# Will this change to a Trainium2 kernel pass its check?

The kernel runs 3 model parts in a row (retnet, t5enc, opt) on the 8 cores of one Trainium2 chip. It is written with Tile and Bass and kept as a source tree under src/, which a build step joins into one file. The check builds it, runs it in the instruction-level simulator with the race detector on, and compares the outputs with a reference. The source before the change passes.

## The change

~~~diff
--- a/src/common/vectors.py
+++ b/src/common/vectors.py
@@ -3,11 +3,11 @@
 class Vectors:
     def __init__(self, env, groups):
         self.env, self.at, self.tiles, self.bf16, self.rows, self.groups = env, {}, [], [], [], groups
-    def load(self):
+    def load(self, queue):
         raw, n, g = self.env.tile("vector_rows", [P, P], BF), 0, len(self.rows)
         for names, view in self.groups[g]:
             count = view.shape[0] // len(names)
-            self.env.nc.scalar.dma_start(out=raw[n : n + view.shape[0], :], in_=view)
+            queue.dma_start(out=raw[n : n + view.shape[0], :], in_=view)
             for name in names:
                 self.at[name] = g, n
                 n += count
--- a/src/retnet/layer.py
+++ b/src/retnet/layer.py
@@ -8,21 +8,19 @@
     def __init__(self, env):
         self.env = env
         self.rows = {config.CHUNKS[0]: inputs.load_blocks(env, config.CHUNKS[0])}
-        env.vectors.load()
+        env.vectors.load(env.nc.scalar)
         self.angle_rows = tables.load_angles(env)
         env.stream.start()
         env.vectors.turn()
         self.angles, self.fade, self.core = None, None, None
         self.keys, self.values, self.mixed = [], [], set()
     def prepare(self):
-        env = self.env
-        self.angles = tables.angles(env, self.angle_rows)
-        self.core = env.nc.gpsimd.partition_id()
-        self.fade = tables.fade(env)
-        env.consts.more(env)
+        self.core = self.env.nc.gpsimd.partition_id()
+        self.fade = tables.fade(self.env)
+        self.env.consts.more(self.env)
     def more_vectors(self):
         for _ in self.env.vectors.groups[1:]:
-            self.env.vectors.load()
+            self.env.vectors.load(self.env.nc.gpsimd)
         yield 20_000
         for _ in self.env.vectors.groups[1:]:
             self.env.vectors.turn()
@@ -33,10 +31,11 @@
         yield lambda: len(self.keys) == c.index
         rows = self.rows.get(c) or inputs.load_blocks(env, c)
         scale = yield from inputs.turn(env, h, c, rows)
+        self.angles = self.angles or tables.angles(env, self.angle_rows)
+        cos, sin = tables.scaled_angles(env, self.angles[c], stats.along_rows(env, scale, c), c)
+        q, k, val, gate = yield from qkvg.run(env, h, scale, cos, sin, c)
         if self.fade is None:
             self.prepare()
-        cos, sin = tables.scaled_angles(env, self.angles[c], stats.along_rows(env, scale, c), c)
-        q, k, val, gate = yield from qkvg.run(env, h, scale, cos, sin, c)
         self.keys.append(k)
         self.values.append(val)
         res = inputs.own_features(env, c, self.core)
~~~

## Review

The diff moves tables.angles, partition_id, fade and consts.more inside src/retnet/layer.py. This look reads the whole of that file: which steps run between inputs.turn and the first use of self.core and self.fade?

~~~text
$ cat -n src/retnet/layer.py | sed -n '1,80p'
1	from src.common import output, project, residual, stats
2	from src.common.dims import J, P
3	from src.common.env import BF
4	from src.common.exchange import Place
5	from src.common.weave import Soon
6	from src.retnet import config, inputs, mlp, qkvg, retention, tables
7	class Layer:
8	    def __init__(self, env):
9	        self.env = env
10	        self.rows = {config.CHUNKS[0]: inputs.load_blocks(env, config.CHUNKS[0])}
11	        env.vectors.load()
12	        self.angle_rows = tables.load_angles(env)
13	        env.stream.start()
14	        env.vectors.turn()
15	        self.angles, self.fade, self.core = None, None, None
16	        self.keys, self.values, self.mixed = [], [], set()
17	    def prepare(self):
18	        env = self.env
19	        self.angles = tables.angles(env, self.angle_rows)
20	        self.core = env.nc.gpsimd.partition_id()
21	        self.fade = tables.fade(env)
22	        env.consts.more(env)
23	    def more_vectors(self):
24	        for _ in self.env.vectors.groups[1:]:
25	            self.env.vectors.load()
26	        yield 20_000
27	        for _ in self.env.vectors.groups[1:]:
28	            self.env.vectors.turn()
29	            yield 0
30	    def line(self, c, hand_over):
31	        env, place = self.env, Place(c, c.index, c.index)
32	        h = env.exchange.feature_view(place)
33	        yield lambda: len(self.keys) == c.index
34	        rows = self.rows.get(c) or inputs.load_blocks(env, c)
35	        scale = yield from inputs.turn(env, h, c, rows)
36	        if self.fade is None:
37	            self.prepare()
38	        cos, sin = tables.scaled_angles(env, self.angles[c], stats.along_rows(env, scale, c), c)
39	        q, k, val, gate = yield from qkvg.run(env, h, scale, cos, sin, c)
40	        self.keys.append(k)
41	        self.values.append(val)
42	        res = inputs.own_features(env, c, self.core)
43	        mix = yield from retention.run(env, q, self.keys, self.values, gate, self.fade, c)
44	        self.mixed.add(c)
45	        yield from project.partial(env, "ret.o", [mix[:, e, :] for e in range(config.KV_TILES)], 2, place, c)
46	        scale = yield from residual.add_and_send(env, place, res, res, "ret.g_m", config.EPS, c)
47	        yield from mlp.run(env, h, scale, place, c)
48	        yield Soon(project.arrival(c))
49	        out = env.tile(f"out_{c.index}", [P, J, c.size], BF)
50	        for j in range(J):
51	            project.add(env, out[:, j, :], res[:, j, :], project.collect(env, place, j))
52	        hand_over(out)
53	        yield 40_000
54	        yield from output.deliver(env, out, c, 0, 20_000)
~~~

Lines 33 to 43 show qkvg.run between inputs.turn and the first use of core and fade; what runs beside them was not shown. From tables.angles and tables.fade in the diff: which tiles, engines, queues and shared constants does src/retnet/tables.py use in each function?

~~~text
$ cat -n src/retnet/tables.py | sed -n '1,75p'
1	from src.common.dims import P
2	from src.common.env import ACT, ALU, BF, F32
3	from src.common.evac import copy
4	from src.common.transpose import transpose_blocks
5	from src.retnet import config
6	from concourse import mybir
7	BLOCKS = config.TOKENS // P
8	def load_angles(env):
9	    out = []
10	    for name in ("retnet_cos", "retnet_sin"):
11	        out.append(env.tile("trig_rows", [P, BLOCKS, P], BF))
12	        env.nc.scalar.dma_start(out=out[-1][:], in_=env.ins[name].rearrange("(b p) f -> p b f", p=P))
13	    return out
14	def angles(env, loaded):
15	    out = {c: [] for c in config.CHUNKS}
16	    for rows in loaded:
17	        for c in config.CHUNKS:
18	            turned = transpose_blocks(env, "wide", [rows[:, b.start // P, :] for b in c.blocks])
19	            tile = env.tile(f"ret_angles_{c.index}", [P, c.size], BF)
20	            copy(env, tile[:].rearrange("p (b q) -> p b q", q=P), turned)
21	            out[c].append(tile)
22	    return out
23	def scaled_angles(env, tables, along, chunk):
24	    out = []
25	    for name, table in zip(("ret_cos", "ret_sin"), tables):
26	        tile = env.tile(f"{name}_{chunk.index}", [P, chunk.size], F32)
27	        env.nc.vector.tensor_tensor(tile[:], table[:], along, ALU.mult)
28	        out.append(tile)
29	    return out
30	def fade(env):
31	    nc = env.nc
32	    decay = env.tile("ret_bn", [P, 1], BF)
33	    nc.gpsimd.dma_start(out=decay[:], in_=env.ins["retnet_log_decay"][0:1].partition_broadcast(P))
34	    decay32 = env.tile("ret_bn", [P, 1], F32)
35	    nc.vector.tensor_copy(decay32[:], decay[:])
36	    gap = env.tile("fade_gap", [P, config.TOKENS], mybir.dt.int32)
37	    nc.gpsimd.iota(gap[:], pattern=[[1, config.TOKENS]], base=0, channel_multiplier=-1)
38	    out = env.tile("ret_fade", [P, config.TOKENS], F32)
39	    nc.vector.tensor_scalar(out[:], gap[:], 0.0, None, ALU.max)
40	    nc.scalar.activation(out[:], out[:], ACT.Exp, scale=decay32[:])
41	    nc.vector.tensor_scalar(out[:], out[:], config.KEY_SCALE, None, ALU.mult)
42	    nc.gpsimd.affine_select(
43	        out[:], out[:], pattern=[[1, config.TOKENS]], compare_op=ALU.is_ge, fill=0.0, base=0, channel_multiplier=-1
44	    )
45	    return out
~~~

Lines 30 to 45 show fade writing ret_bn twice, fade_gap and ret_fade on gpsimd, vector and scalar; lines 9 to 22 show trig_rows and ret_angles. From these names and the vector_rows of the diff: where in src/ is each placed, and where are consts.more, the core id and the users of the vectors?

~~~text
$ grep -rnE 'fade_gap|ret_fade|ret_bn|trig_rows|ret_angles|vector_rows|consts\.more|def more|more_vectors|partition_id|vectors\.' src
src/retnet/headnorm.py:13:        sums = self.env.tile("ret_bn", [P, 6], F32)
src/retnet/layer.py:11:        env.vectors.load()
src/retnet/layer.py:14:        env.vectors.turn()
src/retnet/layer.py:20:        self.core = env.nc.gpsimd.partition_id()
src/retnet/layer.py:22:        env.consts.more(env)
src/retnet/layer.py:23:    def more_vectors(self):
src/retnet/layer.py:24:        for _ in self.env.vectors.groups[1:]:
src/retnet/layer.py:25:            self.env.vectors.load()
src/retnet/layer.py:27:        for _ in self.env.vectors.groups[1:]:
src/retnet/layer.py:28:            self.env.vectors.turn()
src/retnet/inputs.py:25:            gain = env.vectors.columns("ret.g_a", k, HALF).unsqueeze(2).broadcast_to([P, HALF, P])
src/retnet/tables.py:11:        out.append(env.tile("trig_rows", [P, BLOCKS, P], BF))
src/retnet/tables.py:19:            tile = env.tile(f"ret_angles_{c.index}", [P, c.size], BF)
src/retnet/tables.py:32:    decay = env.tile("ret_bn", [P, 1], BF)
src/retnet/tables.py:34:    decay32 = env.tile("ret_bn", [P, 1], F32)
src/retnet/tables.py:36:    gap = env.tile("fade_gap", [P, config.TOKENS], mybir.dt.int32)
src/retnet/tables.py:38:    out = env.tile("ret_fade", [P, config.TOKENS], F32)
src/retnet/plan.py:6:            [(f"ret_angles_{c}", 768, 2), (f"ret_cos_{c}", 1536, 1), (f"ret_sin_{c}", 1536, 1)],
src/retnet/plan.py:7:            [(f"ret_faded_{c}", blocks * 768, 1)],
src/retnet/plan.py:18:    Shared([*_line(0, 3), *_line(1, 6)], [("trig_rows", 1536, 2), ("fade_gap", 3072, 1)]),
src/retnet/plan.py:19:    ("ret_fade", 3072, 1),
src/retnet/plan.py:21:    ("ret_bn", 32, 4),
src/retnet/retention.py:11:    out = env.tile(f"ret_faded_{chunk.index}", [P, last, chunk.size], BF)
src/schedule.py:21:    groups = [named("opt", three), named("retnet", one), named("t5enc", two), [("vectors", first.more_vectors())]]
src/common/consts.py:13:    def more(self, env):
src/common/vectors.py:7:        raw, n, g = self.env.tile("vector_rows", [P, P], BF), 0, len(self.rows)
src/common/residual.py:8:    env.nc.vector.tensor_scalar(out[:], x, env.vectors.column(gain, j), None, ALU.mult)
src/layout.py:17:    ("vector_rows", 256, 2),
src/opt/norm.py:28:            self.send_sums(tiles + [env.vectors.exact(bias, j).broadcast_to(shape) for j in range(J)])
src/opt/layer.py:17:            self.folded[key] = norm.Folded(env, env.vectors.exact_columns(f"opt{i}.b_{which}", 16), tiles)
src/opt/layer.py:43:            project.add(self.env, after[:, j, :], stream.x[:, j, :], total, self.env.vectors.column(bias, j))
src/opt/layer.py:63:            total, bias = project.collect(env, stream.place, j), env.vectors.column(f"opt{i}.b_down", j)
src/opt/mlp.py:16:            folded.take(m, bank, n, env.vectors.column(f"opt{layer}.b_up", m))
src/opt/qkv.py:19:                folded.take(at + m, bank, n, env.vectors.column(f"opt{layer}.b_{name}", m))
src/opt/qkv.py:31:            folded.of(2 * heads.TILES + m, weight.columns(m), env.vectors.column(f"opt{layer}.b_v", m))
~~~

The grep answered where the tiles are placed: trig_rows and fade_gap stand in a Shared entry at src/retnet/plan.py line 18, ret_fade at 19, ret_bn at 21 with 4 slots. Which tiles of the lines 0 and 1 share bytes with trig_rows and fade_gap, at what offsets?

~~~text
$ cat -n src/retnet/plan.py | sed -n '1,40p'
1	from src.common.arena import Shared
2	from src.common.weights import by_columns, by_rows, rows
3	def _line(c, blocks):
4	    return [
5	        Shared(
6	            [(f"ret_angles_{c}", 768, 2), (f"ret_cos_{c}", 1536, 1), (f"ret_sin_{c}", 1536, 1)],
7	            [(f"ret_faded_{c}", blocks * 768, 1)],
8	            [(f"ret_mixT_{c}", 3072, 1)],
9	        ),
10	        (f"ret_q_{c}", 1536, 1),
11	        (f"ret_k_{c}", 1536, 1),
12	        (f"ret_val_{c}", 3072, 1),
13	        (f"ret_gate_{c}", 3072, 1),
14	        Shared([(f"ret_mix_{c}", 2048, 3)], [(f"ret_hid_{c}", 3072, 1)]),
15	        (f"ret_cols_{c}", 32, 4),
16	    ]
17	AREAS = [
18	    Shared([*_line(0, 3), *_line(1, 6)], [("trig_rows", 1536, 2), ("fade_gap", 3072, 1)]),
19	    ("ret_fade", 3072, 1),
20	    Shared([("ret_gated", 1024, 2)], [("ret_own", 512, 3)]),
21	    ("ret_bn", 32, 4),
22	    Shared([("ret_turn", 1536, 4)], [("x_junk", 4096, 1)]),
23	]
24	EARLY = [("x_rows", 4096, 3)]
25	def loads(ins):
26	    w = {k.removeprefix("retnet_w_"): v for k, v in ins.items() if k.startswith("retnet_w_")}
27	    return (
28	        by_columns("ret.q", w["q"], [256])
29	        + by_columns("ret.k", w["k"], [256])
30	        + by_rows("ret.v", w["v"], 8)
31	        + by_rows("ret.g", w["g"], 8)
32	        + by_rows("ret.o", w["o"], 2)
33	        + by_rows("ret.up", w["up"], 8)
34	        + by_rows("ret.down", w["down"], 2)
35	    )
36	def vectors(ins):
37	    return [(["ret.g_a"], rows(ins["retnet_g_a"])), (["ret.g_m"], rows(ins["retnet_g_m"]))]
~~~

The placement list at src/retnet/plan.py line 18 uses Shared, whose meaning is not yet shown. From that name: where is Shared defined and laid out?

~~~text
$ grep -rnE 'Shared|class .*Pool|tile_pool|def tile|addr|release|overlap' src
src/main.py:31:def tile_stack_retnet_t5enc_opt_kernel(tc, ins, outs):
src/retnet/plan.py:1:from src.common.arena import Shared
src/retnet/plan.py:5:        Shared(
src/retnet/plan.py:14:        Shared([(f"ret_mix_{c}", 2048, 3)], [(f"ret_hid_{c}", 3072, 1)]),
src/retnet/plan.py:18:    Shared([*_line(0, 3), *_line(1, 6)], [("trig_rows", 1536, 2), ("fade_gap", 3072, 1)]),
src/retnet/plan.py:20:    Shared([("ret_gated", 1024, 2)], [("ret_own", 512, 3)]),
src/retnet/plan.py:22:    Shared([("ret_turn", 1536, 4)], [("x_junk", 4096, 1)]),
src/common/arena.py:6:    def tile(self, shape, dtype, name):
src/common/arena.py:20:    def tile(self, area, shape, dtype, name=None):
src/common/arena.py:24:class Shared:
src/common/arena.py:30:        if isinstance(row, Shared):
src/common/env.py:16:    def tile(self, area, shape, dtype=BF, name=None):
src/common/linear.py:5:def tiles_by_feature(env, area, weight, moving, tiles, width, evacuate):
src/common/linear.py:12:def tiles_by_token(env, area, tokens, weight, width, blocks, evacuate):
~~~

Line 18 of src/retnet/plan.py lets the two lines share bytes with trig_rows and fade_gap, and the grep showed that Shared is at src/common/arena.py line 24; offsets were not shown. Where does each alternative begin?

~~~text
$ cat -n src/common/arena.py | sed -n '1,80p'
1	from concourse import mybir
2	from src.common.dims import BANK, P
3	class Area:
4	    def __init__(self, pool, base, slot, count):
5	        self.pool, self.base, self.slot, self.count, self.turn = pool, base, slot, count, 0
6	    def tile(self, shape, dtype, name):
7	        size = mybir.dt.size(dtype)
8	        for n in shape[1:]:
9	            size *= n
10	        assert size <= self.slot, (name, size, self.slot)
11	        at = self.base + self.turn % self.count * self.slot
12	        self.turn += 1
13	        return self.pool.tile(list(shape), dtype, name=name, offset=at)
14	class Arena:
15	    def __init__(self, tc, ctx, sbuf, banks):
16	        self.pool = pool = ctx.enter_context(tc.sbuf_pool(name="arena", bufs=1))
17	        psum = ctx.enter_context(tc.psum_pool(name="banks", bufs=1))
18	        self.sbuf = {k: Area(pool, *v) for k, v in sbuf.items()}
19	        self.banks = {k: Area(psum, first * BANK, width * BANK, n) for k, (first, width, n) in banks.items()}
20	    def tile(self, area, shape, dtype, name=None):
21	        return self.sbuf[area].tile(shape, dtype, name or area)
22	    def bank(self, area, shape=(P, 512), dtype=mybir.dt.float32, name=None):
23	        return self.banks[area].tile(shape, dtype, name or area)
24	class Shared:
25	    def __init__(self, *lists):
26	        self.lists = lists
27	def stack(base, *rows):
28	    out = {}
29	    for row in rows:
30	        if isinstance(row, Shared):
31	            stacks = [stack(base, *rows) for rows in row.lists]
32	            for areas, _ in stacks:
33	                out |= areas
34	            base = max(end for _, end in stacks)
35	            continue
36	        name, slot, count = row
37	        assert slot % 32 == 0, name
38	        out[name] = (base, slot, count)
39	        base += slot * count
40	    return out, base
~~~

Arena lines 27 to 40 start each alternative at the same base, each slot following the last; waits were not shown. Relative to that base, slots on plan lines 6, 10 and 18 put ret_sin_0 at 3072 to 4608, ret_q_0 at 4608 to 6144 and fade_gap at 3072 to 6144. How does the pool of the library treat a tile at a given offset over a live one?

~~~text
$ grep -rnE 'offset.*(overlap|None)|overlap|released|was_released|def tile\(|use.after|stale' lib/concourse/tile.py
(library or docs, not printed)
~~~

In lib/concourse/tile.py the grep pointed to the tile method at line 1581, to the overlap fields at lines 596 and 2147, and to release checks; it did not settle a live slot. What does the method at 1581 do: release the overlapped tile, wait for its reader, or raise?

~~~text
$ cat -n lib/concourse/tile.py | sed -n '1575,1654p'
(library or docs, not printed)
~~~

Lines 1581 to 1618 of lib/concourse/tile.py are a wrapper for single tiles without an offset argument, so they did not show the answer. The offset in arena line 13 goes to the pool's own method: what do docs/ say of tiles placed by offset over bytes of another tile?

~~~text
$ grep -rnE 'offset=|overlapping tile|overlapping (bytes|range)|same bytes|stale' docs
(library or docs, not printed)
~~~

Layer lines 38 to 43 take q from qkvg.run to retention.run, with prepare now between them. From those names and ret_q_0: which lines of src/ create ret_q, ret_k, ret_val, ret_gate, ret_mix and who reads q and fade?

~~~text
$ grep -rnE 'ret_(q|k|val|gate|mix|cols|own|turn|gated)|\bfade\b|\bq\b|CHUNKS =|TOKENS =|KV_TILES =' src/retnet
src/retnet/headnorm.py:8:        self.stats = env.tile(f"ret_cols_{chunk.index}", [P, blocks, 2], F32)
src/retnet/headnorm.py:9:        self.rstd = env.tile(f"ret_cols_{chunk.index}", [P, blocks], F32)
src/retnet/headnorm.py:16:        out = self.env.tile(f"ret_mix_{self.index}", [P, config.DV], F32)
src/retnet/headnorm.py:22:        out = self.env.tile("ret_gated", [P, config.DV], BF)
src/retnet/config.py:2:TOKENS = 768
src/retnet/config.py:3:CHUNKS = chunks(TOKENS, 384)
src/retnet/config.py:5:KV_TILES = DV // P
src/retnet/layer.py:15:        self.angles, self.fade, self.core = None, None, None
src/retnet/layer.py:21:        self.fade = tables.fade(env)
src/retnet/layer.py:36:        if self.fade is None:
src/retnet/layer.py:39:        q, k, val, gate = yield from qkvg.run(env, h, scale, cos, sin, c)
src/retnet/layer.py:43:        mix = yield from retention.run(env, q, self.keys, self.values, gate, self.fade, c)
src/retnet/inputs.py:19:    squares = env.tile(f"ret_cols_{chunk.index}", [P, len(blocks)], F32)
src/retnet/inputs.py:24:            turned = transpose_blocks(env, "wide", [rows[:, q * P : (q + 1) * P] for q in range(k, k + HALF)])
src/retnet/inputs.py:28:    scale = env.tile(f"ret_cols_{chunk.index}", [P, len(blocks)], F32)
src/retnet/inputs.py:35:        rows = env.tile("ret_own", [P, FS], BF)
src/retnet/tables.py:20:            copy(env, tile[:].rearrange("p (b q) -> p b q", q=P), turned)
src/retnet/tables.py:30:def fade(env):
src/retnet/mlp.py:13:        pre = env.tile("ret_turn", [P, n], F32)
src/retnet/plan.py:8:            [(f"ret_mixT_{c}", 3072, 1)],
src/retnet/plan.py:10:        (f"ret_q_{c}", 1536, 1),
src/retnet/plan.py:11:        (f"ret_k_{c}", 1536, 1),
src/retnet/plan.py:12:        (f"ret_val_{c}", 3072, 1),
src/retnet/plan.py:13:        (f"ret_gate_{c}", 3072, 1),
src/retnet/plan.py:14:        Shared([(f"ret_mix_{c}", 2048, 3)], [(f"ret_hid_{c}", 3072, 1)]),
src/retnet/plan.py:15:        (f"ret_cols_{c}", 32, 4),
src/retnet/plan.py:20:    Shared([("ret_gated", 1024, 2)], [("ret_own", 512, 3)]),
src/retnet/plan.py:22:    Shared([("ret_turn", 1536, 4)], [("x_junk", 4096, 1)]),
src/retnet/plan.py:28:        by_columns("ret.q", w["q"], [256])
src/retnet/retention.py:9:def faded_scores(env, q, keys, fade, chunk):
src/retnet/retention.py:17:        pairs = [(k[:, i, kb : kb + P], q[:, i, at : chunk.size]) for i in range(2)]
src/retnet/retention.py:21:            out[:, r, at : chunk.size], bank[:, 0:width], fade[:, gap : gap + width], ALU.mult
src/retnet/retention.py:25:def run(env, q, keys, values, gate, fade, chunk):
src/retnet/retention.py:26:    scores = yield from faded_scores(env, q, keys, fade, chunk)
src/retnet/retention.py:28:    out = env.tile(f"ret_mixT_{chunk.index}", [P, config.KV_TILES, chunk.size], BF)
src/retnet/retention.py:32:        bank = env.bank("ret_mix")
src/retnet/qkvg.py:18:        left, right = env.tile("ret_turn", [P, n], F32), env.tile("ret_turn", [P, n], F32)
src/retnet/qkvg.py:35:    q = yield from turned(env, "ret.q.0", "ret_q", h, cos, sin, chunk)
src/retnet/qkvg.py:36:    k = yield from turned(env, "ret.k.0", "ret_k", h, cos, sin, chunk)
src/retnet/qkvg.py:37:    val = yield from by_token(env, "ret.v", "ret_val", h, scale, ACT.Copy, chunk)
(42 lines in all)
~~~

docs/trainium-docs/programming-models/02-tile.md lines 48 to 66 explain overlapping offsets and name a deadlock case. config.py gives 768 tokens in chunks of 384; qkvg.py lines 35 to 37 make q, k and val before prepare. What happens to a tile with readers still to come when a later tile is written on its bytes?

~~~text
$ cat -n docs/trainium-docs/programming-models/02-tile.md | sed -n '46,68p'
(library or docs, not printed)
~~~

retention.py lines 17 and 21 read q, the keys and fade. From qkvg.run at layer line 39: are the q and k tiles wholly written on ret_q_0 and ret_k_0 before it returns, on which engines?

~~~text
$ cat -n src/retnet/qkvg.py | sed -n '1,45p'
1	from src.common.dims import KT, P
2	from src.common.env import ACT, ALU, BF, F32
3	from src.common.linear import accumulate, tiles_by_token
4	from src.common.weights import Rows
5	from src.retnet import config
6	def turned(env, name, area, h, cos, sin, chunk):
7	    nc, n = env.nc, chunk.size
8	    yield from env.stream.wait([name])
9	    weight = env.stream.get(name)
10	    banks = []
11	    for first in (0, 1):
12	        banks.append(env.bank("wide"))
13	        pairs = [(weight[:, k, first : config.DK : 2], h[:, k, :]) for k in range(KT)]
14	        accumulate(env, banks[-1][:, 0:n], pairs)
15	    even, odd = banks
16	    out = env.tile(f"{area}_{chunk.index}", [P, 2, n], BF)
17	    for i, (a, b, op) in enumerate(((even, odd, ALU.subtract), (odd, even, ALU.add))):
18	        left, right = env.tile("ret_turn", [P, n], F32), env.tile("ret_turn", [P, n], F32)
19	        nc.vector.tensor_tensor(left[:], a[:, 0:n], cos[:], ALU.mult)
20	        nc.vector.tensor_tensor(right[:], b[:, 0:n], sin[:], ALU.mult)
21	        nc.vector.tensor_tensor(out[:, i, :], left[:], right[:], op)
22	    env.stream.done(name)
23	    yield 0
24	    return out
25	def by_token(env, name, area, h, scale, func, chunk):
26	    weight = Rows(env.stream, name, KT, 8)
27	    out = env.tile(f"{area}_{chunk.index}", [P, len(chunk.blocks), config.DV], BF)
28	    def evacuate(i, block, bank):
29	        env.nc.scalar.activation(out[:, i, :], bank, func, scale=scale[:, i : i + 1])
30	    tokens = lambda block: [h[:, k, block.here] for k in range(KT)]
31	    yield from tiles_by_token(env, "lin", tokens, weight, config.DV, chunk.blocks, evacuate)
32	    env.stream.done(*weight.names)
33	    return out
34	def run(env, h, scale, cos, sin, chunk):
35	    q = yield from turned(env, "ret.q.0", "ret_q", h, cos, sin, chunk)
36	    k = yield from turned(env, "ret.k.0", "ret_k", h, cos, sin, chunk)
37	    val = yield from by_token(env, "ret.v", "ret_val", h, scale, ACT.Copy, chunk)
38	    gate = yield from by_token(env, "ret.g", "ret_gate", h, scale, ACT.Silu, chunk)
39	    return q, k, val, gate
~~~

The Tile page shows that a first write waits for the last use of earlier tiles on its bytes; qkvg lines 16 to 21 write ret_q_0 on vector before prepare. So fade_gap waits for reads of q. The bank count behind retention lines 17 to 21 was not read and stays open. Does the check find a cycle?

## Verdict

1. The change moves tables.fade from before scaled_angles to after qkvg.run in layer.py, and moves the later vector loads to the gpsimd queue.
2. Offsets relative to the shared base (plan.py lines 5 to 18, arena.py lines 27 to 40): angles 0 to 1536, ret_cos_0 to 3072, ret_sin_0 to 4608, ret_q_0 4608 to 6144. The two trig_rows slots together take 0 to 3072, and fade_gap takes 3072 to 6144.
3. Before, iota wrote fade_gap and tensor_scalar read it (tables.py lines 37 and 39) before ret_sin_0 and ret_q_0 were written; these waited for that read.
4. Now qkvg.py lines 16 to 21 write ret_q_0 first. The Tile rule makes iota wait for the last use of q, a matmul in faded_scores (retention.py line 17). The evacuation at line 21 multiplies by fade, which needs fade_gap. If score banks must be reused before the last q matmul, that matmul waits for an evacuation, which waits for fade, iota and q: a cycle. Tile adds the wait, so a silent overwrite of q is unlikely.
5. Open: the number of score banks was not read. Fewer than one for each score block is likely.
6. Open: the gpsimd queue for vector loads, the slots of vector_rows, partition_id and consts.more were not followed. They weigh less. Deadlock weighs most.

Forecast: deadlock.

## The check

~~~text
tile_stack_retnet_t5enc_opt.py: 48 modules, 1655 lines
E   concourse.bass_interp.DeadlockException: Deadlock detected!
E   Tile ret_o_1_779 (needed by I-16687, InstRemoteWaitInc from src/common/stream.py:80) is waiting for a slot of tag 'offset=151584 bytes=8192 bufs=1 align_bytes=32' of pool 'arena' (bufs=1); all of that tag's slots are held by ret_q_0_146.
E   Tile fade_gap_531 (needed by I-532, InstIota from src/retnet/tables.py:37) is waiting for a slot of tag 'offset=103072 bytes=3072 bufs=1 align_bytes=32' of pool 'arena' (bufs=1); live tiles on the bytes of that tag's free slots: ret_q_0_359.
E   If the tiles on a line above must be live at the same time, raise bufs= for their tag or give some of them another tag.
E   If tiles on the same bytes must be live at the same time, give one of them other bytes, for example with offset= or a larger ring window.
Core 0 deadlocked waiting for tile slot ret_o_1_779 (space=SB, bytes=1048576, tag=Some("offset=151584 bytes=8192 bufs=1 align_bytes=32_arena_95")) in I-16687
Core 0 deadlocked waiting for tile slot fade_gap_531 (space=SB, bytes=393216, tag=Some("offset=103072 bytes=3072 bufs=1 align_bytes=32_arena_95")) in I-532
(cores stuck: [0]; every core's waits and its program are in check.log)
1 failed
~~~

## Finding the cause

The check found a build cycle: fade_gap_531, needed by I-532 from tables.py line 37, waits for live ret_q_0_359. A second line names ret_q_0_146 and stream.py line 80. How many banks do faded_scores take and what reads q and fade there?

~~~text
$ cat -n src/retnet/retention.py | sed -n '1,45p'
1	from src.common.costs import EVACUATE
2	from src.common.dims import P
3	from src.common.env import ALU, BF
4	from src.common.evac import copy
5	from src.common.linear import accumulate
6	from src.common.transpose import transpose_blocks
7	from src.retnet import config
8	from src.retnet.headnorm import HeadNorm
9	def faded_scores(env, q, keys, fade, chunk):
10	    last = chunk.stop // P
11	    out = env.tile(f"ret_faded_{chunk.index}", [P, last, chunk.size], BF)
12	    for r in range(last):
13	        k, kb = keys[r * P // chunk.size], r * P % chunk.size
14	        first = max(chunk.start, r * P)
15	        at, width = first - chunk.start, chunk.stop - first
16	        bank = env.bank("ret_scores")
17	        pairs = [(k[:, i, kb : kb + P], q[:, i, at : chunk.size]) for i in range(2)]
18	        accumulate(env, bank[:, 0:width], pairs)
19	        gap = first - r * P
20	        env.nc.vector.tensor_tensor(
21	            out[:, r, at : chunk.size], bank[:, 0:width], fade[:, gap : gap + width], ALU.mult
22	        )
23	        yield 0
24	    return out
25	def run(env, q, keys, values, gate, fade, chunk):
26	    scores = yield from faded_scores(env, q, keys, fade, chunk)
27	    yield EVACUATE
28	    out = env.tile(f"ret_mixT_{chunk.index}", [P, config.KV_TILES, chunk.size], BF)
29	    blocks = chunk.blocks
30	    norm = HeadNorm(env, chunk)
31	    for i, b in enumerate(blocks):
32	        bank = env.bank("ret_mix")
33	        pairs = []
34	        for r in range(b.start // P + 1):
35	            pairs.append((scores[:, r, b.here], values[r // len(blocks)][:, r % len(blocks), :]))
36	        accumulate(env, bank[:], pairs)
37	        norm.take(i, bank[:], gate[:, i, :])
38	        yield 0
39	    norm.roots()
40	    yield 3 * EVACUATE
41	    for i, b in enumerate(blocks):
42	        gated = norm.gated(i)
43	        turned = transpose_blocks(env, "small", [gated[:, e * P : (e + 1) * P] for e in range(config.KV_TILES)])
44	        copy(env, out[:, :, b.here], turned)
45	        yield 0
~~~

This look follows the second line of the message, ret_o_1_779 waiting for ret_q_0_146 at src/common/stream.py line 80. Is ret_q_0_146 a weight tile of the stream, and what frees it?

~~~text
$ cat -n src/common/stream.py | sed -n '30,105p'
30	    def add(self, loads, low):
31	        for load in loads:
32	            assert load.name not in self.loads, load.name
33	            self.loads[load.name] = load
34	            self.lows[load.name] = low
35	            self.waiting.append(load)
36	    def find(self, load):
37	        low, size = self.lows[load.name], load.size
38	        if not self.live:
39	            return low
40	        head, tail = self.live[0].at, self.live[-1].at + self.live[-1].size
41	        if tail > head:
42	            if tail + size <= self.high:
43	                return tail
44	            return low if low + size <= head else None
45	        return tail if tail + size <= head else None
46	    def start(self):
47	        while self.issue():
48	            pass
49	    def pace(self):
50	        env = self.env
51	        if env.now < self.next or not (load := self.issue()):
52	            return
53	        self.next = max(self.next, env.now - PACE) + PACE * load.slow * load.size / MIB
54	        dep = mybir.DependencyInfo(mybir.DependencyClass.Sync, mybir.DependencyReason.DATA)
55	        env.tc.add_manual_dep(load.section, env.last.ins.name, dep, reason="pace of the loads")
56	    def hurry(self):
57	        self.env.now = max(self.env.now, self.next)
58	        before = self.next
59	        self.pace()
60	        return self.next != before
61	    def aside(self, load, place, when):
62	        self.asides.append((load, place, when))
63	    def issue(self):
64	        for entry in self.asides:
65	            load, place, when = entry
66	            if when():
67	                self.asides.remove(entry)
68	                load.tile = place()
69	                return self.begin(load)
70	        if not self.waiting or (at := self.find(self.waiting[0])) is None:
71	            return None
72	        load = self.waiting.pop(0)
73	        load.at = at
74	        self.live.append(load)
75	        load.tile = self.pool.tile(list(load.source.shape), BF, name=load.name.replace(".", "_"), offset=at)
76	        return self.begin(load)
77	    def begin(self, load):
78	        env, done = self.env, self.done_sems[self.begun % len(self.done_sems)]
79	        self.begun += 1
80	        with env.tc.tile_critical(name="load", done={(done, 16): [load.tile]}) as load.section:
81	            env.nc.sync.dma_start(out=load.tile[:], in_=load.source).then_inc(done, 16)
82	        return load
83	    def get(self, name):
84	        tile = self.loads[name].tile
85	        assert tile is not None, f"{name} is not loaded yet: a load before it is still in use"
86	        return tile
87	    def wait(self, names):
88	        ready = lambda: all(self.loads[n].tile is not None for n in names)
89	        if not ready():
90	            ready.__doc__ = f"loads {names}"
91	            yield ready
92	    def done(self, *names):
93	        for name in names:
94	            self.loads[name].uses -= 1
95	        while self.live and self.live[0].uses == 0:
96	            self.live.pop(0)
~~~

The prepare function still calls consts.more after the fade, and the verdict left it open. This look follows that name to src/common/consts.py: which tiles and engines does more use?

~~~text
$ cat -n src/common/consts.py | sed -n '1,40p'
1	from src.common.costs import WARM
2	from src.common.dims import P
3	from src.common.env import ALU, BF, F32
4	class Consts:
5	    def __init__(self, env):
6	        self.ident32, self.ident = self.ones_where(env, "ident", -1, 0)
7	        self.zeros = env.tile("zeros", [P, WARM], BF)
8	        env.nc.vector.memset(self.zeros[:], 0.0)
9	        self.ones = env.tile("ones", [P, P], BF)
10	        self.ones32 = env.tile("ones32", [P, P], F32)
11	        env.nc.vector.memset(self.ones[:], 1.0)
12	        env.nc.vector.memset(self.ones32[:], 1.0)
13	    def more(self, env):
14	        _, self.flip = self.ones_where(env, "flip", 1, 1 - P)
15	    def epsilons(self, env, values):
16	        self.eps = {}
17	        for value in values:
18	            self.eps[value] = env.tile("eps", [P, 1], F32)
19	            env.nc.vector.memset(self.eps[value][:], value)
20	    def ones_where(self, env, name, step, base):
21	        wide, out = env.tile(f"{name}32", [P, P], F32), env.tile(name, [P, P], BF)
22	        env.nc.vector.memset(wide[:], 0.0)
23	        env.nc.gpsimd.affine_select(
24	            wide[:], wide[:], pattern=[[step, P]], compare_op=ALU.not_equal, fill=1.0, base=base, channel_multiplier=1
25	        )
26	        env.nc.vector.tensor_copy(out[:], wide[:])
27	        return wide, out
~~~

plan.py line 22 holds ret_turn and x_junk, and line 14 holds ret_mix and ret_hid. Which lines of src/ create or name tiles on these areas?

~~~text
$ grep -rnE 'ret_turn|x_junk|ret_mix_|ret_hid_|fade_gap|x_rows|ret_own|ret_gated|"banks|ret_scores|"wide"' src
src/retnet/headnorm.py:16:        out = self.env.tile(f"ret_mix_{self.index}", [P, config.DV], F32)
src/retnet/headnorm.py:22:        out = self.env.tile("ret_gated", [P, config.DV], BF)
src/retnet/inputs.py:13:        rows = env.tile("x_rows", [P, x.shape[1]], BF)
src/retnet/inputs.py:21:        junk = env.tile("x_junk", [P, rows.shape[1]], BF)
src/retnet/inputs.py:24:            turned = transpose_blocks(env, "wide", [rows[:, q * P : (q + 1) * P] for q in range(k, k + HALF)])
src/retnet/inputs.py:35:        rows = env.tile("ret_own", [P, FS], BF)
src/retnet/tables.py:18:            turned = transpose_blocks(env, "wide", [rows[:, b.start // P, :] for b in c.blocks])
src/retnet/tables.py:36:    gap = env.tile("fade_gap", [P, config.TOKENS], mybir.dt.int32)
src/retnet/mlp.py:11:    hidden = env.tile(f"ret_hid_{chunk.index}", [P, config.HIDDEN_TILES, n], BF)
src/retnet/mlp.py:13:        pre = env.tile("ret_turn", [P, n], F32)
src/retnet/plan.py:14:        Shared([(f"ret_mix_{c}", 2048, 3)], [(f"ret_hid_{c}", 3072, 1)]),
src/retnet/plan.py:18:    Shared([*_line(0, 3), *_line(1, 6)], [("trig_rows", 1536, 2), ("fade_gap", 3072, 1)]),
src/retnet/plan.py:20:    Shared([("ret_gated", 1024, 2)], [("ret_own", 512, 3)]),
src/retnet/plan.py:22:    Shared([("ret_turn", 1536, 4)], [("x_junk", 4096, 1)]),
src/retnet/plan.py:24:EARLY = [("x_rows", 4096, 3)]
src/retnet/retention.py:16:        bank = env.bank("ret_scores")
src/retnet/qkvg.py:12:        banks.append(env.bank("wide"))
src/retnet/qkvg.py:18:        left, right = env.tile("ret_turn", [P, n], F32), env.tile("ret_turn", [P, n], F32)
src/common/arena.py:17:        psum = ctx.enter_context(tc.psum_pool(name="banks", bufs=1))
src/common/project.py:16:            env, "wide", weight, moving, range(j, J * CORES, J), n,
src/common/project.py:30:    bank = env.bank("wide")
src/layout.py:66:    "wide": (2, 1, 4),
src/layout.py:67:    "ret_scores": (2, 1, 2),
~~~

The grep and lines 9 to 24 show two ret_scores banks for three score blocks of chunk 0, so the third block's q matmuls need a bank the fade must free. src/layout.py lines 66 and 67 list the banks of wide and ret_scores. Where are ret_turn, flip and vector_rows placed, and what else lies there?

~~~text
$ cat -n src/layout.py | sed -n '1,80p'
1	from src.common.arena import stack
2	from src.opt import plan as opt
3	from src.opt.config import EPS as OPT_EPS
4	from src.retnet import plan as retnet
5	from src.t5enc import plan as t5enc
6	from src.t5enc.config import EPS as T5_EPS
7	LIMIT = 212_800
8	EPSILONS = (T5_EPS, OPT_EPS)
9	_COMMON = [
10	    ("zeros", 1024, 1),
11	    ("ones", 256, 1),
12	    ("ones32", 512, 1),
13	    ("ident", 256, 1),
14	    ("ident32", 512, 1),
15	    ("flip", 256, 1),
16	    ("flip32", 512, 1),
17	    ("vector_rows", 256, 2),
18	    ("vectors_0", 96, 1),
19	    ("vectors_1", 256, 1),
20	    ("vectors_2", 256, 1),
21	    ("exact_0", 64, 1),
22	    ("exact_1", 128, 1),
23	    ("exact_2", 128, 1),
24	    ("eps", 32, 2),
25	    ("dev_rows_0", 768, 1),
26	    ("dev_rows_2", 768, 1),
27	    ("stat_rows_0", 1536, 1),
28	    ("stat_rows_1", 1536, 1),
29	    ("stat_rows_2", 1536, 1),
30	    ("stat_row", 1536, 2),
31	    ("square_0", 1536, 1),
32	    ("square_1", 1536, 1),
33	    ("root", 64, 6),
34	    ("column_0", 32, 1),
35	    ("column_1", 32, 1),
36	    ("top", 32, 16),
37	    ("diag", 512, 2),
38	    ("scale_0", 1536, 1),
39	    ("scale_1", 1536, 1),
40	    ("send_0", 768, 2),
41	    ("send_1", 768, 2),
42	    ("send_2", 384, 2),
43	    ("rows_out_0", 512, 3),
44	    ("rows_out_1", 512, 3),
45	    ("out_0", 1536, 1),
46	    ("out_1", 1536, 1),
47	    ("res_0", 3072, 1),
48	    ("res_1", 3072, 1),
49	    ("h_0", 12416, 1),
50	    ("h_1", 12416, 1),
51	    ("met_0", 12288, 1),
52	    ("met_1", 12288, 1),
53	]
54	_PARTS = [("part_0", 6144, 1), ("part_1", 6144, 1)]
55	SBUF, _at = stack(0, *_COMMON)
56	_parts, _end = stack(_at, *_PARTS)
57	_early, _early_end = stack(_at, *retnet.EARLY)
58	assert _early_end <= _end
59	_layers = [stack(_end, *areas) for areas in (retnet.AREAS, t5enc.AREAS, opt.AREAS)]
60	assert _layers[2][1] <= stack(_end, *t5enc.BEFORE_OPT)[1]
61	for _areas in (_parts, _early, *(areas for areas, _ in _layers)):
62	    SBUF |= _areas
63	LOWS = [_layers[0][1], max(_layers[0][1], _layers[1][1]), _layers[1][1]]
64	BANKS = {
65	    "lin": (0, 1, 2),
66	    "wide": (2, 1, 4),
67	    "ret_scores": (2, 1, 2),
68	    "ret_mix": (4, 1, 2),
69	    "t5_scores": (2, 2, 2),
70	    "opt_scores": (2, 1, 4),
71	    "turned": (6, 1, 1),
72	    "small": (7, 1, 1),
73	}
74	def add_loads(stream, ins):
75	    for loads, low in zip((retnet.loads(ins), t5enc.loads(ins), opt.loads(ins)), LOWS):
76	        stream.add(loads, low)
77	def vectors(ins):
78	    return [retnet.vectors(ins) + t5enc.vectors(ins), *opt.vectors(ins)]
~~~

inputs.py line 21 creates x_junk on the area of ret_turn, and fade runs after inputs.turn. This look follows x_junk and ret_own: which instructions use them, and are they finished without needing the fade?

~~~text
$ cat -n src/retnet/inputs.py | sed -n '1,45p'
1	from concourse import bass
2	from src.common.costs import EVACUATE
3	from src.common.dims import D, FS, J, KT, P
4	from src.common.env import ACT, ALU, BF, F32
5	from src.common.evac import copy
6	from src.common.roots import inverse_root
7	from src.common.transpose import transpose_blocks
8	from src.retnet import config
9	HALF = KT // 2
10	def load_blocks(env, chunk):
11	    x, out = env.ins["retnet_x"], []
12	    for b in chunk.blocks:
13	        rows = env.tile("x_rows", [P, x.shape[1]], BF)
14	        env.nc.sync.dma_start(out=rows[:], in_=x[b.start : b.stop, :])
15	        out.append(rows)
16	    return out
17	def turn(env, every, chunk, blocks):
18	    nc = env.nc
19	    squares = env.tile(f"ret_cols_{chunk.index}", [P, len(blocks)], F32)
20	    for i, (b, rows) in enumerate(zip(chunk.blocks, blocks)):
21	        junk = env.tile("x_junk", [P, rows.shape[1]], BF)
22	        nc.scalar.activation(junk[:], rows[:], ACT.Square, accum_out=squares[:, i : i + 1])
23	        for k in (0, HALF):
24	            turned = transpose_blocks(env, "wide", [rows[:, q * P : (q + 1) * P] for q in range(k, k + HALF)])
25	            gain = env.vectors.columns("ret.g_a", k, HALF).unsqueeze(2).broadcast_to([P, HALF, P])
26	            nc.vector.tensor_tensor(every[:, k : k + HALF, b.here], turned, gain, ALU.mult)
27	            yield 0
28	    scale = env.tile(f"ret_cols_{chunk.index}", [P, len(blocks)], F32)
29	    inverse_root(env, scale[:], squares[:], 1.0 / D, config.EPS)
30	    yield EVACUATE
31	    return scale
32	def own_features(env, chunk, core):
33	    out = env.tile(f"res_{chunk.index}", [P, J, chunk.size], F32)
34	    for b in chunk.blocks:
35	        rows = env.tile("ret_own", [P, FS], BF)
36	        env.nc.gpsimd.dma_start(out=rows[:], in_=env.ins["retnet_x"][b.start : b.stop, bass.ds(core * FS, FS)])
37	        turned = transpose_blocks(env, "small", [rows[:, j * P : (j + 1) * P] for j in range(J)])
38	        copy(env, out[:, :, b.here], turned)
39	    return out
~~~

The diff also sends the later vector loads to the gpsimd queue. This look follows vectors.load and turn: could the raw vector_rows tiles and their loads form a wait with the moved gpsimd work?

~~~text
$ cat -n src/common/vectors.py | sed -n '1,50p'
1	from src.common.dims import P
2	from src.common.env import BF, F32
3	class Vectors:
4	    def __init__(self, env, groups):
5	        self.env, self.at, self.tiles, self.bf16, self.rows, self.groups = env, {}, [], [], [], groups
6	    def load(self, queue):
7	        raw, n, g = self.env.tile("vector_rows", [P, P], BF), 0, len(self.rows)
8	        for names, view in self.groups[g]:
9	            count = view.shape[0] // len(names)
10	            queue.dma_start(out=raw[n : n + view.shape[0], :], in_=view)
11	            for name in names:
12	                self.at[name] = g, n
13	                n += count
14	        self.rows.append((raw, n))
15	    def turn(self):
16	        env, (raw, n) = self.env, self.rows[len(self.tiles)]
17	        turned = env.bank("small", [P, 1024], BF)
18	        env.transpose(turned[:, 0:n], raw[0:n, :], env.consts.ident[0:n, 0:n])
19	        g = len(self.tiles)
20	        self.tiles.append(env.tile(f"vectors_{g}", [P, n], F32))
21	        env.nc.vector.tensor_copy(self.tiles[g][:], turned[:, 0:n])
22	        self.bf16.append(env.tile(f"exact_{g}", [P, n], BF))
23	        env.nc.vector.tensor_copy(self.bf16[g][:], turned[:, 0:n])
24	    def column(self, name, i=0):
25	        return self.columns(name, i, 1)
26	    def exact(self, name, i=0):
27	        return self.exact_columns(name, 1, i)
28	    def exact_columns(self, name, n, i=0):
29	        group, at = self.at[name]
30	        return self.bf16[group][:, at + i : at + i + n]
31	    def columns(self, name, i, n):
32	        group, at = self.at[name]
33	        return self.tiles[group][:, at + i : at + i + n]
~~~

layout.py line 17 gives vector_rows its own bytes, and lines 15 and 16 do so for flip and flip32. inputs.py line 22 fills x_junk and qkvg lines 18 to 21 use ret_turn, both without the fade. Does the kernel pass when fade_gap lies there and no longer over ret_q_0?

The message names fade_gap_531, needed by the iota at tables.py line 37, waiting for live ret_q_0_359. plan.py line 18 places fade_gap at 3072 to 6144 of the shared area, over ret_q_0 at 4608 to 6144. The change moved prepare behind qkvg.run, so q is written before the gap and the iota must wait for the last read of q. Chunk 0 has three score blocks, and layout.py line 67 gives ret_scores two banks. The third block's q matmuls (retention.py lines 17 and 18) need the bank that the product at lines 20 to 22 frees, and that product reads the fade, which is built from the gap: a cycle. The ret_o_1_779 line, waiting for ret_q_0_146 in the weight ring (stream.py line 75), is likely a consequence.

~~~diff
--- a/src/retnet/plan.py
+++ b/src/retnet/plan.py
@@ -15,11 +15,11 @@
         (f"ret_cols_{c}", 32, 4),
     ]
 AREAS = [
-    Shared([*_line(0, 3), *_line(1, 6)], [("trig_rows", 1536, 2), ("fade_gap", 3072, 1)]),
+    Shared([*_line(0, 3), *_line(1, 6)], [("trig_rows", 1536, 2)]),
     ("ret_fade", 3072, 1),
     Shared([("ret_gated", 1024, 2)], [("ret_own", 512, 3)]),
     ("ret_bn", 32, 4),
-    Shared([("ret_turn", 1536, 4)], [("x_junk", 4096, 1)]),
+    Shared([("ret_turn", 1536, 4)], [("x_junk", 4096, 1)], [("fade_gap", 3072, 1)]),
 ]
 EARLY = [("x_rows", 4096, 3)]
 def loads(ins):
~~~

The build likely gets past the scheduler and the check should pass. The iota then waits for the products of q and k that use ret_turn and for the junk writes, which do not need the fade. The area keeps its size of 6144 bytes, and prepare stays behind qkvg.run, as the change intended.

~~~text
tile_stack_retnet_t5enc_opt.py: 48 modules, 1655 lines
Relative error of output 0 in the simulator: 4.509e-03
Relative error of output 1 in the simulator: 6.098e-03
Relative error of output 2 in the simulator: 7.608e-03
1 passed
~~~

The fix was run again with one part left out at a time (lines of the changed kernel):
- src/retnet/plan.py:18: not needed, the check passes without it.
- src/retnet/plan.py:22: needed, the last part left.

What is left of the fix, which passes:

~~~diff
--- a/src/retnet/plan.py
+++ b/src/retnet/plan.py
@@ -19,7 +19,7 @@
     ("ret_fade", 3072, 1),
     Shared([("ret_gated", 1024, 2)], [("ret_own", 512, 3)]),
     ("ret_bn", 32, 4),
-    Shared([("ret_turn", 1536, 4)], [("x_junk", 4096, 1)]),
+    Shared([("ret_turn", 1536, 4)], [("x_junk", 4096, 1)], [("fade_gap", 3072, 1)]),
 ]
 EARLY = [("x_rows", 4096, 3)]
 def loads(ins):
~~~

## Why

The diff moves prepare in src/retnet/layer.py behind qkvg.run. plan.py line 18 placed fade_gap partly over the bytes of ret_q_0, so the iota at tables.py line 37 had to wait for the last use of q. The third score block of chunk 0 needs one of two ret_scores banks back, and the product that frees a bank reads the fade built from fade_gap: a cycle. The scheduler's message names fade_gap_531 waiting for ret_q_0_359, and the check passed once plan.py line 22 put fade_gap on the bytes of ret_turn. The runs isolate neither the part of the bank count nor the ret_o_1_779 line. In these runs, fade_gap over ret_q_0 held with the fade built before q and failed with it built after q; on ret_turn's bytes the later order held.

Read before the verdict: src/retnet/layer.py:1-80, src/retnet/tables.py:1-75, src/retnet/plan.py:1-40, src/common/arena.py:1-80, lib/concourse/tile.py:1575-1654, docs/trainium-docs/programming-models/02-tile.md:46-68, src/retnet/qkvg.py:1-45.
